# Will this change to a Trainium2 kernel pass its check?

The kernel runs 3 model parts in a row (pythia, gemma, granited) on the 8 cores of one Trainium2 chip. It is written with Tile and Bass and kept as a source tree under src/, which a build step joins into one file. The check builds it, runs it in the instruction-level simulator with the race detector on, and compares the outputs with a reference. The source before the change passes.

## The change

~~~diff
--- a/src/common/exchange.py
+++ b/src/common/exchange.py
@@ -66,8 +66,10 @@
         due = []
         for rank, chip in arms(self.tc):
             if not due:
-                all_sends = [(r, to, mask) for r in range(N_CORES) for to, mask, *_ in sends(r, chip)]
-                due = [sum(engines(route(chip[r], chip[to], m)) for r, to, m in all_sends if to == me) for me in range(N_CORES)]
+                due = [0] * N_CORES
+                for sender in range(N_CORES):
+                    for to, mask, *_ in sends(sender, chip):
+                        due[to] += engines(route(chip[sender], chip[to], mask))
             transfers = []
             for to, mask, dst, src in sends(rank, chip):
                 there = bass.Dst(dst, rid=chip[to].rid, pnc=chip[to].pnc, write_sem=arrived.sem)
@@ -87,7 +89,8 @@
     def to_mate(self, dst, src, landing):
         self.direct(lambda rank, chip: [(rank ^ 1, None, dst(rank), src(rank))], landing)
     def pair(self, slots, src, landing):
-        self.direct(lambda rank, chip: [(to, m, slots[rank & 1], src) for to, m in ((rank ^ 1, 0x00FF), (rank, 0xFF00))], landing)
+        two = lambda rank: ((rank ^ 1, 0x00FF), (rank, 0xFF00))
+        self.direct(lambda rank, chip: [(to, mask, slots[rank & 1], src) for to, mask in two(rank)], landing)
     def root(self, dst, src, slot):
         n = src.shape[0] // 8
         def sends(rank, chip):
--- a/src/common/matmul.py
+++ b/src/common/matmul.py
@@ -12,6 +12,8 @@
         nc.tensor.matmul(out, stationary, moving, start=n == 0, stop=n == len(pairs) - 1)
         if n in pauses:
             yield
+def blockwise(nc, out, stationary, moving, first, last):
+    return nc.tensor.matmul(out, stationary, moving, start=first, stop=last, skip_group_check=True)
 def transposes(nc, outs, sources, ident):
     for out, source in zip(outs, sources, strict=True):
         ins = nc.tensor.transpose(out, source, ident)
@@ -26,7 +28,7 @@
 def row_to_all(k, ps, row):
     k.nc.tensor.matmul(ps, k.consts.ones_row[:], row, start=True, stop=True)
 def copy(nc, engine, out, source):
-    return nc.vector.tensor_copy(out, source) if engine == "v" else nc.scalar.copy(out, source)
+    return nc.vector.tensor_copy(out, source) if engine == "dve" else nc.scalar.copy(out, source)
 def keep_warm(k, zeros, n, cols=512):
     ps = k.bank("warm", [P, cols])
     for _ in range(n):
--- a/src/common/norms.py
+++ b/src/common/norms.py
@@ -12,13 +12,13 @@
     k.nc.scalar.activation(root, mean, ACTF.Sqrt, bias=k.consts.column(eps)[:])
     k.nc.vector.reciprocal(out, root)
 def gain(nc, engine, out, values, scale, bias=None):
-    if engine == "s":
+    if engine == "act":
         if bias is None:
             nc.scalar.mul(out, values, scale)
         else:
             nc.scalar.activation(out=out, in_=values, func=ACTF.Identity, scale=scale, bias=bias)
         return
-    unit = nc.vector if engine == "v" else nc.gpsimd
+    unit = nc.vector if engine == "dve" else nc.gpsimd
     if bias is None:
         unit.tensor_scalar_mul(out, values, scale)
     else:
--- a/src/common/reduce.py
+++ b/src/common/reduce.py
@@ -26,7 +26,8 @@
         nc, ident = k.nc, k.consts.ident
         self.k, self.block, self.recv = k, block, recv
         fold = k.map.tile(region, "fold", [P, TOKENS], F32)
-        nc.vector.tensor_reduce(out=fold[:], in_=ident[:].rearrange("p (b m) -> p m b", m=TOKENS), axis=AXIS.X, op=ALU.add)
+        by_token = ident[:].rearrange("p (b m) -> p m b", m=TOKENS)
+        nc.vector.tensor_reduce(out=fold[:], in_=by_token, axis=AXIS.X, op=ALU.add)
         self.select = k.map.tile(region, "select", [P, N_CORES, TOKENS])
         nc.vector.tensor_copy(self.select[:], fold[:].unsqueeze(1).to_broadcast([P, N_CORES, TOKENS]))
         self.spread = k.map.tile(region, "spread", [P, P])
--- a/src/gemma/heads.py
+++ b/src/gemma/heads.py
@@ -13,11 +13,11 @@
     k.ex_kv = open_block(k, "gemma_kv", [*k.k_raw, *k.v], 4, 4)
 def first_tile(k):
     one_plus(k, k.ga, k.ga_raw[:])
-    transpose_x(k, 0, range(3), "v")
+    transpose_x(k, 0, range(3), "dve")
     input_stats(k, 0)
 def first_pair(k):
-    transpose_x(k, 1, (0, 1), "v")
-    transpose_x(k, 1, (2,), "s")
+    transpose_x(k, 1, (0, 1), "dve")
+    transpose_x(k, 1, (2,), "act")
     input_stats(k, 1)
     input_scale(k, 0)
 def k_and_v(k):
@@ -27,8 +27,8 @@
     run(project_v(k, 0))
 def second_pair(k):
     for t in (2, 3):
-        transpose_x(k, t, (0, 1), "v")
-        transpose_x(k, t, (2,), "s")
+        transpose_x(k, t, (0, 1), "dve")
+        transpose_x(k, t, (2,), "act")
         if t == 2:
             run(k.rot0)
     input_stats(k, 2)
--- a/src/gemma/oproj.py
+++ b/src/gemma/oproj.py
@@ -40,14 +40,14 @@
     ps_rest = transposed(k, "x1T", [16, 2, P], [rest[:, j, :] for j in range(2)])
     a, b = k.x1T[t]
     for j in range(2):
-        gain(nc, "v", a[:, j, :], ps[:, j, :], k.gm[:, j : j + 1])
+        gain(nc, "dve", a[:, j, :], ps[:, j, :], k.gm[:, j : j + 1])
     k.ex_h.everyone(k.h_main[t][:].rearrange("p (R j) q -> p R j q", j=2), a[:], "R p j q -> S p R j q")
     for j in range(2):
         k.last_x1T = nc.vector.tensor_scalar_mul(b[:, j, :], ps_rest[:, j, :], k.gr[:, j : j + 1])
     k.ex_h.everyone(k.h_rest[t][:], b[:], "R i j q -> S (R i) j q")
 def mlp_scale(k, t):
     r = scale(k, t, "x")
-    gain(k.nc, "v", k.diag[:], k.consts.ident32[:], r)
+    gain(k.nc, "dve", k.diag[:], k.consts.ident32[:], r)
     yield
     ps = k.bank("r2", [P, P])
     k.nc.tensor.matmul(ps[:], k.consts.ones32[:], k.diag[:], start=True, stop=True)
--- a/src/gemma/qkv.py
+++ b/src/gemma/qkv.py
@@ -13,7 +13,7 @@
     nc = k.nc
     for i in range(2):
         for t in (2 * u, 2 * u + 1):
-            gain(nc, "v", k.rot[:, i, t, :], k.rot_raw[:, i, t, :], k.ra[:, t : t + 1])
+            gain(nc, "dve", k.rot[:, i, t, :], k.rot_raw[:, i, t, :], k.ra[:, t : t + 1])
     yield
     ps = transposed(k, "rot", [P, 4, P], [k.rot[:, i, 2 * u + t, :] for i in range(2) for t in range(2)])
     cos, sin = (ps[:, 2 * i : 2 * i + 2, :].rearrange("p t q -> p (t q)") for i in range(2))
@@ -45,7 +45,7 @@
         if i == 0:
             yield
     for i in range(2):
-        gain(k.nc, "s", k.v_mine[u][:, i, :], ps[:, i, :], k.ra[:, 2 * u + i : 2 * u + i + 1])
+        gain(k.nc, "act", k.v_mine[u][:, i, :], ps[:, i, :], k.ra[:, 2 * u + i : 2 * u + i + 1])
     k.ex_kv.pair([k.v[u][:, h, :, :] for h in range(2)], k.v_mine[u][:], k.v[u])
 def project_q(k, t):
     ps, cols = k.bank("q", [P, 2, P]), slice(P * (t % 2), P * (t % 2) + P)
--- a/src/granited/attention.py
+++ b/src/granited/attention.py
@@ -1,5 +1,5 @@
 from src.common.base import ACTF, ALU, BF16, F32
-from src.common.matmul import accumulate
+from src.common.matmul import accumulate, blockwise
 from src.common.order import apart
 from src.common.softmax import exp_rows, row_shift
 from src.common.vector import add_scaled
@@ -9,20 +9,20 @@
 def act(k, name, shape, dtype=BF16):
     return k.map.turn("act", name, shape, dtype, n=1)
 def qkv_matmuls(k, xg, wq, wkv, between):
-    mm, ps = k.nc.tensor.matmul, k.bank("mm", [128, 3, BATCH])
+    ps = k.bank("mm", [128, 3, BATCH])
     for c in range(KCH):
         for j in range(2):
-            mm(ps[:, j, :], wq[:, c, 128 * j : 128 * j + 128], xg[:, c, :], start=c == 0 and j == 0, stop=c == KCH - 1, skip_group_check=True)
+            w = wq[:, c, 128 * j : 128 * j + 128]
+            blockwise(k.nc, ps[:, j, :], w, xg[:, c, :], c == 0 and j == 0, c == KCH - 1)
     mid = between()
     accumulate(k.nc, ps[:, 2, :], [(wkv[:, c, :], xg[:, c, :]) for c in range(KCH)], first=False, skip_group_check=True)
     return ps, mid
 def rotate(k, qkv):
-    mm = k.nc.tensor.matmul
     ps = k.bank("mm", [128, GRP, BATCH])
     ps_k = k.bank("small", [128, BATCH])
     for g in range(GRP):
-        mm(ps[:, g, :], k.const["rot_q%d" % (g % 2)][:], qkv[:, g // 2, :], start=g == 0, stop=True, skip_group_check=True)
-    k.last_rotated = mm(ps_k[:], k.const["rot_k"][:], qkv[:, 2, :], start=True, stop=True)
+        blockwise(k.nc, ps[:, g, :], k.const[f"rot_q{g % 2}"][:], qkv[:, g // 2, :], g == 0, True)
+    k.last_rotated = accumulate(k.nc, ps_k[:], [(k.const["rot_k"][:], qkv[:, 2, :])])
     return ps, ps_k
 def scores(k):
     qx, kt, ps = k.const["qx"], k.const["kt"], k.bank("s", [128, 2, 512])
@@ -31,10 +31,8 @@
             for c in range(2):
                 b, rows = 8 * j + i, slice(64 * c, 64 * c + 64)
                 lo = 32 * b - 4 * i
-                k.nc.tensor.matmul(
-                    ps[32 * j : 32 * j + 32, c, 0:129], qx[rows, lo : lo + 32], kt[rows, b, 0:129],
-                    start=i == 0, stop=i == 7, skip_group_check=True,
-                )
+                out = ps[32 * j : 32 * j + 32, c, 0:129]
+                blockwise(k.nc, out, qx[rows, lo : lo + 32], kt[rows, b, 0:129], i == 0, i == 7)
     return ps
 def projections(k, l, xt, gain, wkv, beside_norm):
     v, s, c = k.nc.vector, k.nc.scalar, k.const
@@ -83,10 +81,9 @@
                 for j in range(4):
                     b1, c4 = 4 * j + i, 2 * h + cc
                     lo = 32 * b1 - 8 * i
-                    k.nc.tensor.matmul(
-                        mix[32 * j : 32 * j + 32, :], ptx[:, 2 * cc + h, lo : lo + 32], vc[:, b1, E * c4 : E * c4 + E],
-                        start=cc == 0 and h == 0 and i == 0, stop=cc == 1 and h == 1 and i == 3, skip_group_check=True,
-                    )
+                    probs, values = ptx[:, 2 * cc + h, lo : lo + 32], vc[:, b1, E * c4 : E * c4 + E]
+                    first, last = (cc, h, i) == (0, 0, 0), (cc, h, i) == (1, 1, 3)
+                    blockwise(k.nc, mix[32 * j : 32 * j + 32, :], probs, values, first, last)
     return mix
 def attention(k, l, xt, gain, wkv, beside_norm=lambda: None, beside_scores=lambda: None):
     v, s, t = k.nc.vector, k.nc.scalar, k.nc.tensor
@@ -112,7 +109,8 @@
     mt = k.bank("mm", [64, 128], BF16)
     gate = t.transpose(mt[:], mixn[:], k.consts.ident[:])
     send = k.map.turn("act", "mix_send", [64, 2, 2 * BATCH])
-    v.tensor_copy(send[:].rearrange("p g0 (g1 b) -> p g0 g1 b", g1=2), mt[:].rearrange("p (b g1 g0) -> p g0 g1 b", g1=2, g0=2))
+    by_group = mt[:].rearrange("p (b g1 g0) -> p g0 g1 b", g1=2, g0=2)
+    v.tensor_copy(send[:].rearrange("p g0 (g1 b) -> p g0 g1 b", g1=2), by_group)
     k.loads.advance(gate)
     mg = k.recv["mg", l % 2]
     k.ex.all_gather(lambda rank: [(mg[64 * g0 : 64 * g0 + 64, rank, :], send[:, g0, :]) for g0 in range(2)], mg, 32)
--- a/src/granited/consts.py
+++ b/src/granited/consts.py
@@ -1,5 +1,5 @@
-from src.common.base import ALU, BF16
-from src.common.matmul import transposes
+from src.common.base import BF16
+from src.common.matmul import blockwise, transposes
 from src.common.vector import add_scaled
 from src.granited.config import BATCH, D, E, KCH, LAYERS
 def load_small(k):
@@ -33,12 +33,12 @@
     v.memset(one[:], 1.0)
     turn = k.bank("small", [128, 2])
     for i in range(2):
-        nc.tensor.matmul(turn[:, i : i + 1], wide[:, i].rearrange("o q n -> o (q n)"), one[:], start=True, stop=True, skip_group_check=True)
+        blockwise(nc, turn[:, i : i + 1], wide[:, i].rearrange("o q n -> o (q n)"), one[:], True, True)
     v.tensor_scalar_mul(cs[:], turn[:], 0.125)
     for q in (1, 3):
         rows = slice(32 * q, 32 * q + 32)
         v.tensor_scalar_mul(cs[rows, 1:2], cs[rows, 1:2], -1.0)
-    v.tensor_scalar(out=full[:], in0=c["keep"][:].rearrange("p a b -> p (a b)"), scalar1=cs[:, 0:1], scalar2=None, op0=ALU.mult)
+    v.tensor_scalar_mul(full[:], c["keep"][:].rearrange("p a b -> p (a b)"), cs[:, 0:1])
     swap = c["swap"][:].rearrange("p a b c -> p (a b c)")
     add_scaled(nc, full[:], swap, cs[:, 1:2], full[:])
     v.tensor_copy(c["rot_q0"][0:64], full[0:64])
--- a/src/granited/keys.py
+++ b/src/granited/keys.py
@@ -4,6 +4,7 @@
 from src.granited.config import E, KCH
 from src.granited.loads import of
 BLOCKS = ((0, 0), (0, 1), (1, 0), (1, 1))
+ENGINES = ("dve", "act")
 def key_blocks(k, layer, blocks):
     nc, kt, ident = k.nc, k.const["kt"], k.consts.ident
     (kc,) = of(k, layer, "kc")
@@ -13,12 +14,12 @@
         return transposes(nc, [ps[:, j, :] for j in range(8)], [kc[:, a : a + 128] for a in at], ident[:])
     def empty(ps, t, h):
         dst = kt[:, :, 64 * h : 64 * h + 64].rearrange("p b (q u) -> p b q u", q=4)[:, :, :, 8 * t : 8 * t + 8]
-        return copy(nc, "vs"[h], dst, ps[:].rearrange("p u (b q) -> p b q u", q=4))
+        return copy(nc, ENGINES[h], dst, ps[:].rearrange("p u (b q) -> p b q u", q=4))
     steps = []
     for n, (t, h) in enumerate(blocks):
         last = all(other != h for _, other in blocks[n + 1 :])
         steps.append((
-            lambda ps, t=t, h=h: fill(ps, t, h), ("dve", "act")[h], lambda ps, t=t, h=h: empty(ps, t, h), [kt] * last,
+            lambda ps, t=t, h=h: fill(ps, t, h), ENGINES[h], lambda ps, t=t, h=h: empty(ps, t, h), [kt] * last,
         ))
     bank_pipeline(k.keys_relay, "key_blocks", steps, banks, [kc, ident])
 def join_kv(k, layer):
--- a/src/granited/mlp.py
+++ b/src/granited/mlp.py
@@ -1,5 +1,6 @@
 from src.common.base import ACTF, ALU, BF16, F32
 from src.common.exchange import row_halves
+from src.common.matmul import blockwise
 from src.granited.attention import act
 from src.granited.config import BATCH, KCH, LAYERS
 from src.granited.loads import of
@@ -8,8 +9,8 @@
     ps = k.bank("mm", [128, 2, 128])
     for c in range(KCH):
         for q in range(4):
-            k.nc.tensor.matmul(ps[32 * q : 32 * q + 32], xg[:, c, :], wgu[c // 4][:, :, c % 4, q::4],
-                               start=c == 0, stop=c == KCH - 1, skip_group_check=True)
+            w = wgu[c // 4][:, :, c % 4, q::4]
+            blockwise(k.nc, ps[32 * q : 32 * q + 32], xg[:, c, :], w, c == 0, c == KCH - 1)
         if c == 7:
             mid = between()
     return ps, mid
@@ -45,8 +46,8 @@
     for a, wd in enumerate(of(k, l, "wd0", "wd1")):
         for ch in range(KCH):
             for part in range(2):
-                last = k.nc.tensor.matmul(ps[:, part, :], wd[:, ch, part::2], hg[:, a, BATCH * ch : BATCH * ch + BATCH],
-                                          start=a == 0 and ch == 0 and part == 0, stop=a == 1 and ch == KCH - 1, skip_group_check=True)
+                w, x = wd[:, ch, part::2], hg[:, a, BATCH * ch : BATCH * ch + BATCH]
+                last = blockwise(k.nc, ps[:, part, :], w, x, (a, ch, part) == (0, 0, 0), (a, ch) == (1, KCH - 1))
     if l + 1 < LAYERS:
         k.loads.advance(last)
     return ps
--- a/src/granited/norm.py
+++ b/src/granited/norm.py
@@ -1,4 +1,5 @@
 from src.common.base import ALU, BF16, F32
+from src.common.matmul import accumulate, blockwise
 from src.common.norms import rstd_sqrt
 from src.granited.config import BATCH, D, EPS, KCH
 def small(k, name, cols, dtype=F32):
@@ -7,9 +8,7 @@
     g = k.bank("small", [128, BATCH])
     for c in range(KCH):
         q = c % 4
-        k.nc.tensor.matmul(
-            g[32 * q : 32 * q + 32, :], xt[:, c, :], xt[:, c, :], start=c < 4, stop=c >= KCH - 4, skip_group_check=True
-        )
+        blockwise(k.nc, g[32 * q : 32 * q + 32, :], xt[:, c, :], xt[:, c, :], c < 4, c >= KCH - 4)
     return g
 def scaled_input(k, xt, gain, g, cols):
     v = k.nc.vector
@@ -32,8 +31,7 @@
     return xg, (hi, lo)
 def mean_square(k, parts, spread):
     ms = k.bank("small", [128, parts[0].shape[1]])
-    for i, part in enumerate(parts):
-        k.nc.tensor.matmul(ms[:], spread, part[:], start=i == 0, stop=i == 1)
+    accumulate(k.nc, ms[:], [(spread, part[:]) for part in parts])
     return ms
 def rstd(k, ms):
     root, r = small(k, "root", ms.shape[1]), small(k, "rstd", ms.shape[1])
--- a/src/granited/plan.py
+++ b/src/granited/plan.py
@@ -13,7 +13,8 @@
     m, c, k.streamed = k.map, {}, {}
     k.gain_rows = m.tile("gain_rows", "gain_rows", [2 * LAYERS, D])
     for name, shape in (
-        ("kt", [BATCH, KT_PITCH]), ("angles", [2, 32]), ("mask", [BATCH]), ("ones", [128]), ("rot_q0", [128]), ("rot_q1", [128]), ("rot_k", [128]),
+        ("kt", [BATCH, KT_PITCH]), ("angles", [2, 32]), ("mask", [BATCH]), ("ones", [128]),
+        ("rot_q0", [128]), ("rot_q1", [128]), ("rot_k", [128]),
         ("qx", [BATCH * 32 + 32]), ("ptx", [4, 16 * 32 + 32]), ("keep", [2, 64]),
         ("swap", [2, 2, 32]), ("full", [128]), ("rep_m", [4, BATCH]),
     ):
@@ -22,7 +23,12 @@
     c["cs"] = m.tile("const", "cos_sin", [128, 2], F32)
     k.own = m.tile("const", "x_own", [BATCH, OWN])
     k.const = c
-    shapes = (("mg", "recv", [8, 2 * BATCH]), ("xm", "xm", [KCH, BATCH]), ("hg", "recv", [2, KCH * BATCH]), ("xa", "recv2", [KCH, BATCH]))
-    k.recv = {(name, l): m.tile(region, f"{name}_{l}", [128] + shape) for name, region, shape in shapes for l in range(2)}
+    k.recv = {}
+    for name, region, shape in (
+        ("mg", "recv", [8, 2 * BATCH]), ("xm", "xm", [KCH, BATCH]), ("hg", "recv", [2, KCH * BATCH]),
+        ("xa", "recv2", [KCH, BATCH]),
+    ):
+        for l in range(2):
+            k.recv[name, l] = m.tile(region, f"{name}_{l}", [128] + shape)
     return k
 
--- a/src/granited/residual.py
+++ b/src/granited/residual.py
@@ -7,7 +7,8 @@
 from src.granited.loads import of
 def transpose_own(k):
     ps = k.bank("mm", [128, 2, BATCH], BF16)
-    transposes(k.nc, [ps[:, i, :] for i in range(2)], [k.own[:, i::2] for i in range(2)], k.consts.ident[0:BATCH, 0:BATCH])
+    square = k.consts.ident[0:BATCH, 0:BATCH]
+    transposes(k.nc, [ps[:, i, :] for i in range(2)], [k.own[:, i::2] for i in range(2)], square)
     xr = k.map.turn("recv2", "xr", [128, 2, BATCH], F32)
     k.nc.vector.tensor_copy(xr[:], ps[:])
     return xr
@@ -22,7 +23,8 @@
     send = k.map.turn("act", "x_send", [128, 2 * BATCH])
     flat = lambda t: t[:].rearrange("p a b -> p (a b)")
     add_scaled(k.nc, send[:], flat(ps), 0.5, flat(xr))
-    place = lambda rank, rows: dst[16 * rank + rows.start // 8 : 16 * rank + rows.stop // 8].rearrange("p c b -> p (c b)")
+    flat_dst, at = dst[:].rearrange("p c b -> p (c b)"), lambda rank, row: 16 * rank + row // 8
+    place = lambda rank, rows: flat_dst[at(rank, rows.start) : at(rank, rows.stop)]
     k.ex.all_gather(row_halves(place, send), dst, 32)
     new = k.map.turn("recv2", "xr", [128, 2, BATCH], F32)
     add_scaled(k.nc, new[:], ps[:], 0.5, xr[:])
--- a/src/pythia/attention.py
+++ b/src/pythia/attention.py
@@ -13,7 +13,7 @@
     masked_shift(k.nc, sm[:, 0:n], nmax[:], sc[:, 0:n], k.mask[:, T - n : T], SCALE)
     k.pe[i, h] = k.map.turn("att", "pe", [P, T])
     exp_rows(k.nc, k.pe[i, h][:, 0:n], sm[:, 0:n], nmax[:], negated=True)
-def att_probs_t(k, i, h, engine="v"):
+def att_probs_t(k, i, h, engine="dve"):
     pe = k.pe.pop((i, h))
     ps = transposed(k, "probs", [P, i + 1, P], [pe[:, j * P : (j + 1) * P] for j in range(i + 1)])
     k.pt[i, h] = k.map.turn("att", "pt", [P, NT, P])
@@ -34,7 +34,7 @@
     ready = next((f for f in k.flight if f.stage == "scored" and now - f.at >= 2), None)
     done = next((f for f in k.flight if f.stage == "transposed"), None)
     if ready:
-        att_probs_t(k, *ready.unit, "s")
+        att_probs_t(k, *ready.unit, "act")
         ready.stage = "transposed"
     if unit:
         att_scores(k, *unit)
--- a/src/pythia/head.py
+++ b/src/pythia/head.py
@@ -17,16 +17,16 @@
             qkv_step(k, i, j)
 def pair_group(k, a):
     ps = transpose_group(k, PAIR, a, a + 4)
-    gain_attn(k, PAIR, a, a + 4, ps, "vs")
-    copy_norm(k, PAIR, a, a + 4, ps, "s")
+    gain_attn(k, PAIR, a, a + 4, ps, ("dve", "act"))
+    copy_norm(k, PAIR, a, a + 4, ps, "act")
 def tile_group(k, i, a, b, gains):
     ps = transpose_group(k, (i,), a, b)
-    if gains == "v":
-        copy_norm(k, (i,), a, b, ps, "v")
+    if gains == "dve":
+        copy_norm(k, (i,), a, b, ps, "dve")
         gain_attn_sbuf(k, i, a, b)
     else:
-        gain_attn(k, (i,), a, b, ps, gains)
-        copy_norm(k, (i,), a, b, ps, "v")
+        gain_attn(k, (i,), a, b, ps, (gains,))
+        copy_norm(k, (i,), a, b, ps, "dve")
 def first_tiles(k):
     warm(k, 6)
     stats_begin(k, 0, False)
@@ -41,24 +41,24 @@
     stats_act(k, 1)
     spread_rotary(k)
     stats_dve(k, 1, True, (0,))
-    gain_attn(k, (0,), 0, 2, tr0[0], "v")
+    gain_attn(k, (0,), 0, 2, tr0[0], ("dve",))
     stats_dve(k, 1, True, (1, 2))
     stats_end(k, 1)
     qkv_banks(k, 0)
     steps(k, (0,), range(2))
-    gain_attn(k, (0,), 2, 5, tr0[1], "v")
-    gain_attn(k, (0,), 5, 8, tr0[2], "s")
+    gain_attn(k, (0,), 2, 5, tr0[1], ("dve",))
+    gain_attn(k, (0,), 5, 8, tr0[2], ("act",))
     normalize(k, 1)
     mlp_gains(k)
     for (a, b), ps in zip(GROUPS, tr0):
-        copy_norm(k, (0,), a, b, ps, "s")
+        copy_norm(k, (0,), a, b, ps, "act")
     warm(k, 4)
     steps(k, (0,), range(2, 4))
     tr1 = [transpose_group(k, (1,), a, b) for a, b in GROUPS]
     for (a, b), ps in zip(GROUPS, tr1):
-        gain_attn(k, (1,), a, b, ps, "v")
+        gain_attn(k, (1,), a, b, ps, ("dve",))
     for (a, b), ps in zip(GROUPS, tr1):
-        copy_norm(k, (1,), a, b, ps, "s")
+        copy_norm(k, (1,), a, b, ps, "act")
     qkv_banks(k, 1)
     steps(k, (1,), range(4))
 def head(k):
@@ -82,11 +82,11 @@
     stats_act(k, 3)
     stats_dve(k, 3, True)
     steps(k, PAIR, range(12, 16))
-    tile_group(k, 2, 0, 8, "v")
+    tile_group(k, 2, 0, 8, "dve")
     stats_end(k, 3)
     normalize(k, 3)
     steps(k, PAIR, (16, 17))
-    tile_group(k, 2, 8, 16, "s")
+    tile_group(k, 2, 8, 16, "act")
     steps(k, PAIR, (18, 19))
     k.last_group = transpose_group(k, (2,), 16, 20)
 
--- a/src/pythia/norm.py
+++ b/src/pythia/norm.py
@@ -51,9 +51,9 @@
 def gain_mlp(k, tiles, a, b):
     cols = columns(tiles)
     for j in range(a, b):
-        gain(k.nc, "g", k.hmT[:, j, cols], k.hmT[:, j, cols], k.gm[:, 0, j : j + 1], k.gm[:, 1, j : j + 1])
+        gain(k.nc, "pool", k.hmT[:, j, cols], k.hmT[:, j, cols], k.gm[:, 0, j : j + 1], k.gm[:, 1, j : j + 1])
 def gain_attn_sbuf(k, i, a, b):
     cols = columns((i,))
     for j in range(a, b):
-        gain(k.nc, "v", k.haT[:, j, cols], k.hmT[:, j, cols], k.ga[:, j, 0:1], k.ga[:, j, 1:2])
+        gain(k.nc, "dve", k.haT[:, j, cols], k.hmT[:, j, cols], k.ga[:, j, 0:1], k.ga[:, j, 1:2])
 
--- a/src/pythia/qkv.py
+++ b/src/pythia/qkv.py
@@ -37,7 +37,7 @@
     qkv_bias(k, i, 0)
     qkv_bias(k, i, 1)
     qkv_rotary(k, i)
-def qk_transpose(k, i, engine="v"):
+def qk_transpose(k, i, engine="dve"):
     ps = transposed(k, "qkt", [HD, 2 * HC, P], [k.qk[i][:, j, :] for j in range(2 * HC)])
     copy(k.nc, engine, k.qkT[:HD, :, i * P : (i + 1) * P], ps[:])
 
--- a/src/pythia/second.py
+++ b/src/pythia/second.py
@@ -9,27 +9,27 @@
     return [lambda j=j: qkv_step(k, i, j) for j in range(KD)]
 def tile_two(k, work):
     qkv_evacuate(k, 0)
-    copy_norm(k, (2,), 16, 20, k.last_group, "v")
+    copy_norm(k, (2,), 16, 20, k.last_group, "dve")
     gain_attn_sbuf(k, 2, 16, 20)
     qkv_evacuate(k, 1)
     gain_mlp(k, (2,), 0, KD)
     work.run(5)
     first = transpose_group(k, (3,), 0, 8, "norm3")
-    gain_attn(k, (3,), 0, 8, first, "s")
+    gain_attn(k, (3,), 0, 8, first, ("act",))
     work.run(3)
     third = transpose_group(k, (3,), 16, 20, "norm3")
-    gain_attn(k, (3,), 16, 20, third, "s")
+    gain_attn(k, (3,), 16, 20, third, ("act",))
     work.run(2)
-    qk_transpose(k, 0, "v")
+    qk_transpose(k, 0, "dve")
     work.run(2)
     slot(k, (0, 0))
-    copy_norm(k, (3,), 0, 8, first, "v")
-    copy_norm(k, (3,), 16, 20, third, "v")
+    copy_norm(k, (3,), 0, 8, first, "dve")
+    copy_norm(k, (3,), 16, 20, third, "dve")
     work.run(1)
-    qk_transpose(k, 1, "s")
+    qk_transpose(k, 1, "act")
     slot(k, (0, 1))
     second = transpose_group(k, (3,), 8, 16, "norm3")
-    copy_norm(k, (3,), 8, 16, second, "v")
+    copy_norm(k, (3,), 8, 16, second, "dve")
     for n, unit in enumerate(((0, 2), (0, 3), (1, 0), (1, 1))):
         work.run(2)
         slot(k, unit)
@@ -46,7 +46,7 @@
     mix_transpose(k, 0)
     work.run(3)
     slot(k)
-    qk_transpose(k, 2, "s")
+    qk_transpose(k, 2, "act")
     work.run(2)
     slot(k, (2, 0))
     work.run(3)
--- a/src/pythia/sums.py
+++ b/src/pythia/sums.py
@@ -42,7 +42,8 @@
     b16 = k.map.tile("res", "b16", [P, 2, NCH * OW])
     for j, name in enumerate(("b_o", "b_down")):
         src = k.ins[name][:].rearrange("(c s f) -> c s f", c=NCH, s=N_CORES)[:, bass.ds(rank, 1), :]
-        k.stream.beside(nc.sync, b16[:, j].rearrange("p (c f) -> p c f", c=NCH).unsqueeze(2), src.partition_broadcast(P))
+        dst = b16[:, j].rearrange("p (c f) -> p c f", c=NCH).unsqueeze(2)
+        k.stream.beside(nc.sync, dst, src.partition_broadcast(P))
     bsum = k.map.tile("spare", "bsum", [P, NCH * OW], F32)
     nc.gpsimd.tensor_tensor(out=bsum[:], in0=b16[:, 0], in1=b16[:, 1], op=ALU.add)
     x16, xres = k.map.tile("res", "x16", [P, total]), k.map.tile("res", "xres", [P, total], F32)
--- a/src/pythia/up.py
+++ b/src/pythia/up.py
@@ -24,7 +24,7 @@
     work.run(5)
     slot(k)
     work.run(5)
-    qk_transpose(k, 3, "s")
+    qk_transpose(k, 3, "act")
     work.run(4)
     slot(k, (3, 0))
     work.run(6)
~~~

## Review

The change replaces the engine letters v, s and g by dve, act and pool in several files and moves matmuls into a helper. Which lines in src/ still hold or compare a one-letter engine name?

~~~text
$ grep -rnE '"(v|s|g|vs|sv|vg|gv|sg|vvs|vsv|svs|vss)"' src
src/pythia/norm.py:54:        gain(k.nc, "g", k.hmT[:, j, cols], k.hmT[:, j, cols], k.gm[:, 0, j : j + 1], k.gm[:, 1, j : j + 1])
src/pythia/norm.py:58:        gain(k.nc, "v", k.haT[:, j, cols], k.hmT[:, j, cols], k.ga[:, j, 0:1], k.ga[:, j, 1:2])
src/pythia/head.py:20:    gain_attn(k, PAIR, a, a + 4, ps, "vs")
src/pythia/head.py:21:    copy_norm(k, PAIR, a, a + 4, ps, "s")
src/pythia/head.py:24:    if gains == "v":
src/pythia/head.py:25:        copy_norm(k, (i,), a, b, ps, "v")
src/pythia/head.py:29:        copy_norm(k, (i,), a, b, ps, "v")
src/pythia/head.py:44:    gain_attn(k, (0,), 0, 2, tr0[0], "v")
src/pythia/head.py:49:    gain_attn(k, (0,), 2, 5, tr0[1], "v")
src/pythia/head.py:50:    gain_attn(k, (0,), 5, 8, tr0[2], "s")
src/pythia/head.py:54:        copy_norm(k, (0,), a, b, ps, "s")
src/pythia/head.py:59:        gain_attn(k, (1,), a, b, ps, "v")
src/pythia/head.py:61:        copy_norm(k, (1,), a, b, ps, "s")
src/pythia/head.py:85:    tile_group(k, 2, 0, 8, "v")
src/pythia/head.py:89:    tile_group(k, 2, 8, 16, "s")
src/pythia/plan.py:12:    k.v = m.tile("att", "v", [P, NT, HC, HD + 1])
src/pythia/up.py:27:    qk_transpose(k, 3, "s")
src/pythia/attention.py:16:def att_probs_t(k, i, h, engine="v"):
src/pythia/attention.py:37:        att_probs_t(k, *ready.unit, "s")
src/pythia/qkv.py:40:def qk_transpose(k, i, engine="v"):
src/pythia/second.py:12:    copy_norm(k, (2,), 16, 20, k.last_group, "v")
src/pythia/second.py:18:    gain_attn(k, (3,), 0, 8, first, "s")
src/pythia/second.py:21:    gain_attn(k, (3,), 16, 20, third, "s")
src/pythia/second.py:23:    qk_transpose(k, 0, "v")
src/pythia/second.py:26:    copy_norm(k, (3,), 0, 8, first, "v")
src/pythia/second.py:27:    copy_norm(k, (3,), 16, 20, third, "v")
src/pythia/second.py:29:    qk_transpose(k, 1, "s")
src/pythia/second.py:32:    copy_norm(k, (3,), 8, 16, second, "v")
src/pythia/second.py:49:    qk_transpose(k, 2, "s")
src/gemma/plan.py:27:    k.v = m.tiles("qkv", "v", 2, [P, 2, 2, P])
src/gemma/qkv.py:16:            gain(nc, "v", k.rot[:, i, t, :], k.rot_raw[:, i, t, :], k.ra[:, t : t + 1])
src/gemma/qkv.py:42:    ps = k.bank("v", [P, 2, P])
src/gemma/qkv.py:48:        gain(k.nc, "s", k.v_mine[u][:, i, :], ps[:, i, :], k.ra[:, 2 * u + i : 2 * u + i + 1])
src/gemma/heads.py:16:    transpose_x(k, 0, range(3), "v")
src/gemma/heads.py:19:    transpose_x(k, 1, (0, 1), "v")
src/gemma/heads.py:20:    transpose_x(k, 1, (2,), "s")
src/gemma/heads.py:30:        transpose_x(k, t, (0, 1), "v")
src/gemma/heads.py:31:        transpose_x(k, t, (2,), "s")
src/gemma/oproj.py:43:        gain(nc, "v", a[:, j, :], ps[:, j, :], k.gm[:, j : j + 1])
src/gemma/oproj.py:50:    gain(k.nc, "v", k.diag[:], k.consts.ident32[:], r)
(47 lines in all)
~~~

The forty lines printed for pythia and gemma each appear changed in the diff where they name an engine; seven more lines of the list were cut off. Which lines below src/granited hold a one-letter engine name?

~~~text
$ grep -rnE '"(v|s|g|vs|sv|vg|gv|sg|vvs|vsv|svs|vss)"' src/granited
src/granited/attention.py:28:    qx, kt, ps = k.const["qx"], k.const["kt"], k.bank("s", [128, 2, 512])
src/granited/keys.py:16:        return copy(nc, "vs"[h], dst, ps[:].rearrange("p u (b q) -> p b q u", q=4))
~~~

The lists show letters in granited only at keys.py:16 as engine. Which lines below src/common name an engine by letter or by the words dve, act or pool, and so decide the dispatch?

~~~text
$ grep -rnE '"(v|s|g|vs|dve|act|pool|pe)"|engine' src/common
src/common/handover.py:5:def own_columns(k, engine, copy, dst, rows, width):
src/common/handover.py:6:    copy(dst, rows[:, bass.ds(k.rank(engine) * width, width)])
src/common/layer.py:10:    def rank(self, engine):
src/common/layer.py:11:        if id(engine) not in self.ranks:
src/common/layer.py:12:            self.ranks[id(engine)] = engine.partition_id()
src/common/layer.py:13:        return self.ranks[id(engine)]
src/common/relay.py:3:    def __init__(self, k, name, engines):
src/common/relay.py:6:        self.queues = {"pe": nc.tensor, "dve": nc.vector, "act": nc.scalar}
src/common/relay.py:7:        self.sems = {e: k.tc.alloc_semaphore(f"{name}_{e}") for e in engines}
src/common/relay.py:13:            for engine in self.sems:
src/common/relay.py:14:                if self.counts[engine]:
src/common/relay.py:15:                    self.finished((self.sems[engine], self.counts[engine]), [])
src/common/relay.py:16:    def signal(self, engine, ins):
src/common/relay.py:17:        ins.then_inc(self.sems[engine], 1)
src/common/relay.py:18:        self.counts[engine] += 1
src/common/relay.py:19:        return self.sems[engine], self.counts[engine]
src/common/relay.py:20:    def wait(self, engine, mark):
src/common/relay.py:21:        self.queues[engine].wait_ge(*mark)
src/common/relay.py:27:        for n, (fill, engine, empty, tiles) in enumerate(steps):
src/common/relay.py:30:                relay.wait("pe", out[n - len(banks)])
src/common/relay.py:31:            full = relay.signal("pe", fill(ps))
src/common/relay.py:32:            relay.wait(engine, full)
src/common/relay.py:33:            out.append(relay.signal(engine, empty(ps)))
src/common/routes.py:15:def engines(mask):
src/common/plan.py:64:        "xT": (0, 1, 6), "k": (2,), "v": (3,), "rot": (7,), "q": (4, 5), "scores": (6,), "probs": (1,), "mix": (7,),
src/common/plan.py:68:    "granited": {"s": (6,), "kt": (5, 0), "mm": (1, 2, 3), "small": (4,)},
src/common/matmul.py:28:def copy(nc, engine, out, source):
src/common/matmul.py:29:    return nc.vector.tensor_copy(out, source) if engine == "v" else nc.scalar.copy(out, source)
src/common/exchange.py:3:from src.common.routes import BY_XOR, TO_ROOT, arms, engines, route
src/common/exchange.py:70:                due = [sum(engines(route(chip[r], chip[to], m)) for r, to, m in all_sends if to == me) for me in range(N_CORES)]
src/common/exchange.py:74:                how = dict(dma_engine_mask=route(chip[rank], chip[to], mask))
src/common/exchange.py:81:            own = sum(engines(t.dma_engine_mask) for t in transfers)
src/common/norms.py:14:def gain(nc, engine, out, values, scale, bias=None):
src/common/norms.py:15:    if engine == "s":
src/common/norms.py:21:    unit = nc.vector if engine == "v" else nc.gpsimd
~~~

Letters are compared at matmul.py:29 and norms.py:15 and 21; relay.py:6 keys its queues by word. What do the bodies of accumulate, transposes, copy and the other helpers in matmul.py do with start, stop, skip_group_check and their return value?

~~~text
$ cat -n src/common/matmul.py | sed -n '1,60p'
1	from src.common.base import BF16, P
2	def accumulate(nc, out, pairs, first=True, last=True, **how):
3	    pairs = list(pairs)
4	    for n, (stationary, moving) in enumerate(pairs):
5	        ins = nc.tensor.matmul(
6	            out, stationary, moving, start=first and n == 0, stop=last and n == len(pairs) - 1, **how
7	        )
8	    return ins
9	def accumulating(nc, out, pairs, pauses=()):
10	    pairs = list(pairs)
11	    for n, (stationary, moving) in enumerate(pairs):
12	        nc.tensor.matmul(out, stationary, moving, start=n == 0, stop=n == len(pairs) - 1)
13	        if n in pauses:
14	            yield
15	def transposes(nc, outs, sources, ident):
16	    for out, source in zip(outs, sources, strict=True):
17	        ins = nc.tensor.transpose(out, source, ident)
18	    return ins
19	def transposed(k, use, shape, sources, ident=None):
20	    ps = k.bank(use, shape, BF16)
21	    transposes(k.nc, [ps[:, i, :] for i in range(shape[1])], sources, k.consts.ident[:] if ident is None else ident)
22	    return ps
23	def rows_to_columns(k, ps, rows, square):
24	    for i in range(rows.shape[1]):
25	        k.nc.tensor.matmul(ps[:, i, :], rows[:, i, :], k.consts.ident[square, square], start=True, stop=True)
26	def row_to_all(k, ps, row):
27	    k.nc.tensor.matmul(ps, k.consts.ones_row[:], row, start=True, stop=True)
28	def copy(nc, engine, out, source):
29	    return nc.vector.tensor_copy(out, source) if engine == "v" else nc.scalar.copy(out, source)
30	def keep_warm(k, zeros, n, cols=512):
31	    ps = k.bank("warm", [P, cols])
32	    for _ in range(n):
33	        k.nc.tensor.matmul(ps[:], zeros[:, 0:P], zeros[:, 0:cols], start=True, stop=True)
~~~

accumulate returns its last matmul. In exchange.py, how are due, transfers and the semaphore counts formed?

~~~text
$ cat -n src/common/exchange.py | sed -n '1,80p'
1	import concourse.bass as bass
2	from src.common.base import GROUP, N_CORES
3	from src.common.routes import BY_XOR, TO_ROOT, arms, engines, route
4	RING = 59
5	class Exchange:
6	    def __init__(self, tc):
7	        self.tc, self.blocks = tc, []
8	def open_block(k, name, outs, arrivals, lanes, pile=False):
9	    blocks = k.exchange.blocks
10	    blocks.append(Block(k.exchange.tc, name, outs, arrivals, lanes, pile, first=not blocks))
11	    return blocks[-1]
12	class Block:
13	    def __init__(self, tc, name, outs, arrivals, lanes, pile, first):
14	        self.tc, self.pile = tc, pile
15	        n = RING if first else arrivals + lanes
16	        self.block = tc.collective(replica_groups=GROUP, shared_outs=[o[:] for o in outs], sems=n, stream=name)
17	        self.cc = self.block.__enter__()
18	        slots = list(self.cc.sems)[n - arrivals - lanes :]
19	        self.arrivals, self.lanes = slots[:arrivals], slots[arrivals:]
20	        self.unread = []
21	        self.expected = {}
22	    def arrival(self):
23	        sem = self.arrivals.pop(0)
24	        self.expected[id(sem)] = 0
25	        return sem
26	    def landed(self, sem, acquire):
27	        return self.cc.wait_inc(sem, self.expected.pop(id(sem)), acquire=[a[:] for a in acquire])
28	    def turn(self):
29	        self.lanes.append(self.lanes.pop(0))
30	    def _lane(self):
31	        lane = self.lanes[0]
32	        if not self.pile:
33	            self.turn()
34	            while any(u[0] is lane for u in self.unread):
35	                self.settle_oldest()
36	        return lane
37	    def settle_oldest(self):
38	        lane = self.unread[0][0]
39	        mine = [u for u in self.unread if u[0] is lane]
40	        self.unread = [u for u in self.unread if u[0] is not lane]
41	        count = sum(u[1] for u in mine)
42	        self.cc.wait_inc(lane, count, acquire_for_writing=[u[2] for u in mine], block_collective=True)
43	    def settle(self, keep=0):
44	        while len(self.unread) > keep:
45	            self.settle_oldest()
46	    def release(self, tile):
47	        while any(u[2].tensor.name == tile[:].tensor.name for u in self.unread):
48	            self.settle_oldest()
49	    def _sent(self, lane, count, src):
50	        if self.block is not None:
51	            self.block.__exit__(None, None, None)
52	            self.block = None
53	        self.unread.append((lane, count, src))
54	    def broadcast(self, dst, src, to=None, **pattern):
55	        arrived, lane = to or self.arrivals.pop(0), self._lane()
56	        inc = self.cc.remote_dma_broadcast_einops(dst, src, remote_sem=arrived, local_sem=lane, **pattern)
57	        self._sent(lane, self.tc.nc.gpsimd.remote_dma_broadcast_local_sem_inc, src)
58	        if to is None:
59	            self.cc.wait_inc(arrived, inc, acquire=[dst])
60	        else:
61	            self.expected[id(to)] += inc
62	    def everyone(self, dst, src, pattern):
63	        self.broadcast(dst, src, repeat=pattern)
64	    def direct(self, sends, landing, packets=None):
65	        arrived, lane = self.arrivals.pop(0), self._lane()
66	        due = []
67	        for rank, chip in arms(self.tc):
68	            if not due:
69	                all_sends = [(r, to, mask) for r in range(N_CORES) for to, mask, *_ in sends(r, chip)]
70	                due = [sum(engines(route(chip[r], chip[to], m)) for r, to, m in all_sends if to == me) for me in range(N_CORES)]
71	            transfers = []
72	            for to, mask, dst, src in sends(rank, chip):
73	                there = bass.Dst(dst, rid=chip[to].rid, pnc=chip[to].pnc, write_sem=arrived.sem)
74	                how = dict(dma_engine_mask=route(chip[rank], chip[to], mask))
75	                if packets is None:
76	                    transfers.append(bass.RemoteDMATransfer(srcs=[src], dsts=[there], **how))
77	                else:
78	                    form = bass.DmaForm("packet", rows=packets)
79	                    transfers.append(bass.RemoteDMATransfer(pieces=[([bass.Src(src)], [there])], forms=[form], **how))
80	            self.cc.remote_dma_fused(transfers, local_sem=lane)
~~~

direct computes due once, on the first arm, from the sends of that chip; old and new sum the same terms per receiver. How do lines 80 on use due, and what are pair, root and all_gather?

~~~text
$ cat -n src/common/exchange.py | sed -n '80,140p'
80	            self.cc.remote_dma_fused(transfers, local_sem=lane)
81	            own = sum(engines(t.dma_engine_mask) for t in transfers)
82	            if len(set(due)) > 1 and due[rank]:
83	                self.cc.wait_inc(arrived, due[rank], acquire=[landing[:]])
84	        self._sent(lane, own, src)
85	        if len(set(due)) == 1:
86	            return self.cc.wait_inc(arrived, due[0], acquire=[landing[:]])
87	    def to_mate(self, dst, src, landing):
88	        self.direct(lambda rank, chip: [(rank ^ 1, None, dst(rank), src(rank))], landing)
89	    def pair(self, slots, src, landing):
90	        self.direct(lambda rank, chip: [(to, m, slots[rank & 1], src) for to, m in ((rank ^ 1, 0x00FF), (rank, 0xFF00))], landing)
91	    def root(self, dst, src, slot):
92	        n = src.shape[0] // 8
93	        def sends(rank, chip):
94	            mask = [e for e in range(16) if TO_ROOT[rank // 4] >> e & 1]
95	            return [(0, 1 << e, slot(rank)[n * i : n * i + n], src[n * i : n * i + n]) for i, e in enumerate(mask)]
96	        self.direct(sends, dst, n)
97	    def all_gather(self, halves, landing, packets):
98	        def sends(rank, chip):
99	            pairs = [(to, BY_XOR[chip[to].pnc ^ chip[rank].pnc]) for to in range(N_CORES)]
100	            return [(to, 1 << e, *half) for to, two in pairs for e, half in zip(two, halves(rank))]
101	        self.direct(sends, landing, packets)
102	def row_halves(place, src):
103	    n = src.shape[0] // 2
104	    return lambda rank: [(place(rank, rows), src[rows]) for rows in (slice(0, n), slice(n, 2 * n))]
~~~

In residual.py, what are dst, row_halves and place, and does any line rely on dst being sliced as a tile rather than as a view?

~~~text
$ cat -n src/granited/residual.py | sed -n '1,50p'
1	from src.common.base import BF16, F32
2	from src.common.exchange import open_block, row_halves
3	from src.common.handover import store
4	from src.common.matmul import accumulate, transposes
5	from src.common.vector import add_scaled
6	from src.granited.config import BATCH, D, KCH, OWN
7	from src.granited.loads import of
8	def transpose_own(k):
9	    ps = k.bank("mm", [128, 2, BATCH], BF16)
10	    transposes(k.nc, [ps[:, i, :] for i in range(2)], [k.own[:, i::2] for i in range(2)], k.consts.ident[0:BATCH, 0:BATCH])
11	    xr = k.map.turn("recv2", "xr", [128, 2, BATCH], F32)
12	    k.nc.vector.tensor_copy(xr[:], ps[:])
13	    return xr
14	def project_out(k, l, mg):
15	    ps, (wo,) = k.bank("mm", [128, 2, BATCH]), of(k, l, "wo")
16	    for part in range(2):
17	        pairs = [(wo[:, ch, part::2], mg[:, ch // 2, BATCH * (ch % 2) : BATCH * (ch % 2) + BATCH]) for ch in range(KCH)]
18	        last = accumulate(k.nc, ps[:, part, :], pairs)
19	    k.loads.advance(last)
20	    return ps
21	def add_and_gather(k, ps, xr, dst):
22	    send = k.map.turn("act", "x_send", [128, 2 * BATCH])
23	    flat = lambda t: t[:].rearrange("p a b -> p (a b)")
24	    add_scaled(k.nc, send[:], flat(ps), 0.5, flat(xr))
25	    place = lambda rank, rows: dst[16 * rank + rows.start // 8 : 16 * rank + rows.stop // 8].rearrange("p c b -> p (c b)")
26	    k.ex.all_gather(row_halves(place, send), dst, 32)
27	    new = k.map.turn("recv2", "xr", [128, 2, BATCH], F32)
28	    add_scaled(k.nc, new[:], ps[:], 0.5, xr[:])
29	    return new
30	def open_output(k):
31	    k.out_rows = k.map.tile("rows", "out_rows", [BATCH, D])
32	    k.ex_rows = open_block(k, "granited_rows", [k.out_rows], 1, 1)
33	def finish(k, ps, xr):
34	    nc = k.nc
35	    last = k.map.tile("act", "last", [128, 2, BATCH])
36	    add_scaled(nc, last[:], ps[:], 0.5, xr[:])
37	    rows = k.bank("mm", [BATCH, 2, 128], BF16)
38	    transposes(nc, [rows[:, i, :] for i in range(2)], [last[:, i, :] for i in range(2)], k.consts.ident[:])
39	    fin = k.map.tile("act", "fin", [BATCH, 128, 2])
40	    nc.vector.tensor_copy(fin[:], rows[:].rearrange("b p m -> b m p"))
41	    fin = fin[:].rearrange("b m p -> b (m p)")
42	    place = lambda rank, rows: k.out_rows[rows, OWN * rank : OWN * rank + OWN]
43	    k.ex_rows.all_gather(row_halves(place, fin), k.out_rows, 16)
44	    store(k, nc.sync, slice(0, BATCH), slice(0, D), k.out_rows[:])
~~~

In norm.py of granited, how many parts reach mean_square, whose stop flag was fixed at the second part and now falls on the last?

~~~text
$ cat -n src/granited/norm.py | sed -n '1,55p'
1	from src.common.base import ALU, BF16, F32
2	from src.common.norms import rstd_sqrt
3	from src.granited.config import BATCH, D, EPS, KCH
4	def small(k, name, cols, dtype=F32):
5	    return k.map.turn("small", f"{name}{cols}", [128, cols], dtype)
6	def gram(k, xt):
7	    g = k.bank("small", [128, BATCH])
8	    for c in range(KCH):
9	        q = c % 4
10	        k.nc.tensor.matmul(
11	            g[32 * q : 32 * q + 32, :], xt[:, c, :], xt[:, c, :], start=c < 4, stop=c >= KCH - 4, skip_group_check=True
12	        )
13	    return g
14	def scaled_input(k, xt, gain, g, cols):
15	    v = k.nc.vector
16	    xg = k.map.turn("act", "xg", [128, KCH, BATCH], n=1)
17	    h = KCH // 2
18	    v.tensor_mul(xg[:, :h, :], xt[:, :h, :], gain[:, :h, :])
19	    full = small(k, "diag", BATCH)
20	    if cols == 1:
21	        row = small(k, "dsum", 1)
22	        v.scalar_tensor_tensor(
23	            out=full[:], in0=g[:], scalar=1.0 / D, in1=k.const["mask"][:], op0=ALU.mult, op1=ALU.mult, accum_out=row[:]
24	        )
25	        full = row
26	    else:
27	        v.tensor_mul(full[:], g[:], k.const["mask"][:])
28	    v.tensor_mul(xg[:, h:, :], xt[:, h:, :], gain[:, h:, :])
29	    hi, lo = small(k, "hi", cols, BF16), small(k, "lo", cols, BF16)
30	    v.tensor_copy(hi[:], full[:])
31	    v.tensor_sub(lo[:], full[:], hi[:])
32	    return xg, (hi, lo)
33	def mean_square(k, parts, spread):
34	    ms = k.bank("small", [128, parts[0].shape[1]])
35	    for i, part in enumerate(parts):
36	        k.nc.tensor.matmul(ms[:], spread, part[:], start=i == 0, stop=i == 1)
37	    return ms
38	def rstd(k, ms):
39	    root, r = small(k, "root", ms.shape[1]), small(k, "rstd", ms.shape[1])
40	    rstd_sqrt(k, r[:], root[:], ms[:], EPS)
41	    return r
~~~

scaled_input returns two parts, so mean_square stops on the second as before. In attention.py of granited, do the rewritten matmuls keep operands, order, start and stop?

~~~text
$ cat -n src/granited/attention.py | sed -n '1,70p'
1	from src.common.base import ACTF, ALU, BF16, F32
2	from src.common.matmul import accumulate
3	from src.common.order import apart
4	from src.common.softmax import exp_rows, row_shift
5	from src.common.vector import add_scaled
6	from src.granited.config import BATCH, E, GRP, KCH
7	from src.granited.loads import of
8	from src.granited.norm import gram, mean_square, rstd, scaled_input, small
9	def act(k, name, shape, dtype=BF16):
10	    return k.map.turn("act", name, shape, dtype, n=1)
11	def qkv_matmuls(k, xg, wq, wkv, between):
12	    mm, ps = k.nc.tensor.matmul, k.bank("mm", [128, 3, BATCH])
13	    for c in range(KCH):
14	        for j in range(2):
15	            mm(ps[:, j, :], wq[:, c, 128 * j : 128 * j + 128], xg[:, c, :], start=c == 0 and j == 0, stop=c == KCH - 1, skip_group_check=True)
16	    mid = between()
17	    accumulate(k.nc, ps[:, 2, :], [(wkv[:, c, :], xg[:, c, :]) for c in range(KCH)], first=False, skip_group_check=True)
18	    return ps, mid
19	def rotate(k, qkv):
20	    mm = k.nc.tensor.matmul
21	    ps = k.bank("mm", [128, GRP, BATCH])
22	    ps_k = k.bank("small", [128, BATCH])
23	    for g in range(GRP):
24	        mm(ps[:, g, :], k.const["rot_q%d" % (g % 2)][:], qkv[:, g // 2, :], start=g == 0, stop=True, skip_group_check=True)
25	    k.last_rotated = mm(ps_k[:], k.const["rot_k"][:], qkv[:, 2, :], start=True, stop=True)
26	    return ps, ps_k
27	def scores(k):
28	    qx, kt, ps = k.const["qx"], k.const["kt"], k.bank("s", [128, 2, 512])
29	    for i in range(8):
30	        for j in range(4):
31	            for c in range(2):
32	                b, rows = 8 * j + i, slice(64 * c, 64 * c + 64)
33	                lo = 32 * b - 4 * i
34	                k.nc.tensor.matmul(
35	                    ps[32 * j : 32 * j + 32, c, 0:129], qx[rows, lo : lo + 32], kt[rows, b, 0:129],
36	                    start=i == 0, stop=i == 7, skip_group_check=True,
37	                )
38	    return ps
39	def projections(k, l, xt, gain, wkv, beside_norm):
40	    v, s, c = k.nc.vector, k.nc.scalar, k.const
41	    g = gram(k, xt)
42	    xg, parts = scaled_input(k, xt, gain, g, BATCH)
43	    wkv = beside_norm() or wkv
44	    (wq,) = of(k, l, "wq")
45	    ps, ms = qkv_matmuls(k, xg, wq, wkv, lambda: mean_square(k, parts, c["ones"][:]))
46	    r = rstd(k, ms)
47	    qkv = act(k, "qkv", [128, 3, BATCH])
48	    s.copy(qkv[:], ps[:])
49	    s.preload_act_table(ACTF.Exp)
50	    rot, rot_k = rotate(k, qkv)
51	    if l == 0:
52	        k.loads.advance(k.last_rotated)
53	    v.tensor_mul(
54	        c["qx"][:, 0 : 32 * BATCH].rearrange("p (b f) -> p b f", f=32)[:, :, 0:GRP],
55	        rot[:].rearrange("p g b -> p b g"), r[:].unsqueeze(2).to_broadcast([128, BATCH, GRP]),
56	    )
57	    v.tensor_mul(c["kt"][:, :, 128:129], rot_k[:].unsqueeze(2), r[:].unsqueeze(2))
58	    return qkv, r
59	def new_values(k, qkv, r):
60	    vrep = act(k, "vrep", [128, BATCH, GRP])
61	    spread = lambda t: t.unsqueeze(2).to_broadcast([64, BATCH, GRP])
62	    k.nc.gpsimd.tensor_mul(vrep[64:128], spread(qkv[64:128, 2, :]), spread(r[64:128, :]))
63	    vx = k.bank("small", [128, E], BF16)
64	    k.nc.tensor.transpose(vx[:], vrep[64:128].rearrange("p b g -> p (b g)"), k.consts.ident[64:128, 64:128])
65	    return vx
66	def spread_probs(k, p):
67	    v, s, t, ident, ptx = k.nc.vector, k.nc.scalar, k.nc.tensor, k.consts.ident, k.const["ptx"]
68	    blocks = ptx[:, :, 0 : 16 * 32].rearrange("p a (b f) -> p a b f", f=32)
69	    for cc in range(2):
70	        pt = k.bank("mm", [128, 2, 128], BF16)
~~~

The rewritten loops keep operands, order and flags. In plan.py of granited, does the new loop for k.recv create the tiles in the same order?

~~~text
$ cat -n src/granited/plan.py | sed -n '1,40p'
1	from src.common.arena import Map
2	from src.common.base import F32
3	from src.common.layer import Layer
4	from src.granited.config import BATCH, D, KCH, KT_PITCH, LAYERS, OWN
5	def place(name, layer):
6	    n = layer % 2
7	    fixed = {"wk": "q0", "wv": "q0", "vc": "v1" if layer else "v0"}
8	    two = {"wq": "q%d", "kc": "k%d", "wo": "o%d", "wd0": "d%d0", "wd1": "d%d1"}
9	    two.update({"wgu0": "gu%d0", "wgu1": "gu%d0", "wgu2": "gu%d1", "wgu3": "gu%d1"})
10	    return fixed[name] if name in fixed else two[name] % n
11	def begin(program, ins, out):
12	    k = Layer(program, Map(program.arena, "granited"), ins, out)
13	    m, c, k.streamed = k.map, {}, {}
14	    k.gain_rows = m.tile("gain_rows", "gain_rows", [2 * LAYERS, D])
15	    for name, shape in (
16	        ("kt", [BATCH, KT_PITCH]), ("angles", [2, 32]), ("mask", [BATCH]), ("ones", [128]), ("rot_q0", [128]), ("rot_q1", [128]), ("rot_k", [128]),
17	        ("qx", [BATCH * 32 + 32]), ("ptx", [4, 16 * 32 + 32]), ("keep", [2, 64]),
18	        ("swap", [2, 2, 32]), ("full", [128]), ("rep_m", [4, BATCH]),
19	    ):
20	        c[name] = m.tile("const", name, [128] + shape)
21	    c["wide"], c["one"] = m.tile("const", "wide", [1, 2, 4, 32]), m.tile("const", "one", [1, 1])
22	    c["cs"] = m.tile("const", "cos_sin", [128, 2], F32)
23	    k.own = m.tile("const", "x_own", [BATCH, OWN])
24	    k.const = c
25	    shapes = (("mg", "recv", [8, 2 * BATCH]), ("xm", "xm", [KCH, BATCH]), ("hg", "recv", [2, KCH * BATCH]), ("xa", "recv2", [KCH, BATCH]))
26	    k.recv = {(name, l): m.tile(region, f"{name}_{l}", [128] + shape) for name, region, shape in shapes for l in range(2)}
27	    return k
~~~

The k.recv loop creates tiles in the same order. In norm.py of pythia, how does gain_attn choose among engines when it is given a tuple instead of a string?

~~~text
$ cat -n src/pythia/norm.py | sed -n '30,62p'
30	    k.nc.vector.bn_aggr(out=k.mv[i][:], in_=k.st[i][:])
31	    rstd_exp(k, k.rstd[i][:], k.mv[i][:, 1:2], EPS)
32	def normalize(k, i):
33	    k.xn[i] = k.map.turn("head", "xn", [P, D])
34	    for x, cols in zip(k.x[i], (slice(0, SPLIT), slice(SPLIT, D))):
35	        k.nc.vector.tensor_scalar(
36	            out=k.xn[i][:, cols], in0=x[:], scalar1=k.mv[i][:, 0:1], scalar2=k.rstd[i][:],
37	            op0=ALU.subtract, op1=ALU.mult,
38	        )
39	def columns(tiles):
40	    return slice(tiles[0] * P, (tiles[-1] + 1) * P)
41	def transpose_group(k, tiles, a, b, use="norm"):
42	    xv = [k.xn[i][:].rearrange("t (p k) -> t k p", k=KD) for i in tiles]
43	    ps = transposed(k, use, [P, (b - a) * len(tiles), P], [x[:, j, :] for j in range(a, b) for x in xv])
44	    return ps[:].rearrange("p (k i) q -> p k (i q)", i=len(tiles))
45	def gain_attn(k, tiles, a, b, ps, engines):
46	    for j in range(a, b):
47	        engine = engines[(j - a) % len(engines)]
48	        gain(k.nc, engine, k.haT[:, j, columns(tiles)], ps[:, j - a, :], k.ga[:, j, 0:1], k.ga[:, j, 1:2])
49	def copy_norm(k, tiles, a, b, ps, engine):
50	    copy(k.nc, engine, k.hmT[:, a:b, columns(tiles)], ps)
51	def gain_mlp(k, tiles, a, b):
52	    cols = columns(tiles)
53	    for j in range(a, b):
54	        gain(k.nc, "g", k.hmT[:, j, cols], k.hmT[:, j, cols], k.gm[:, 0, j : j + 1], k.gm[:, 1, j : j + 1])
55	def gain_attn_sbuf(k, i, a, b):
56	    cols = columns((i,))
57	    for j in range(a, b):
58	        gain(k.nc, "v", k.haT[:, j, cols], k.hmT[:, j, cols], k.ga[:, j, 0:1], k.ga[:, j, 1:2])
~~~

gain_attn indexes engines, so a tuple keeps each name whole, where a bare word such as dve would be read letter by letter. Where is add_and_gather called, and is its dst a tile with three axes whose first two after the partition flatten as flat_dst needs?

~~~text
$ grep -rnE 'add_and_gather|k\.recv\[|transpose_own|mean_square\(' src/granited
src/granited/layers.py:11:from src.granited.residual import add_and_gather, finish, open_output, project_out, transpose_own
src/granited/layers.py:30:    k.xr = transpose_own(k)
src/granited/layers.py:40:    k.xr = add_and_gather(k, ps, k.xr, k.recv["xm", l % 2])
src/granited/layers.py:43:    hg = mlp(k, l, k.recv["xm", l % 2], gain)
src/granited/layers.py:48:        k.xt = k.recv["xa", l % 2]
src/granited/layers.py:49:        k.xr = add_and_gather(k, ps, k.xr, k.xt)
src/granited/norm.py:33:def mean_square(k, parts, spread):
src/granited/mlp.py:21:    gu, ms = gate_up(k, xg, of(k, l, "wgu0", "wgu1", "wgu2", "wgu3"), lambda: mean_square(k, parts, spread))
src/granited/mlp.py:38:    hg = k.recv["hg", l % 2]
src/granited/attention.py:45:    ps, ms = qkv_matmuls(k, xg, wq, wkv, lambda: mean_square(k, parts, c["ones"][:]))
src/granited/attention.py:117:    mg = k.recv["mg", l % 2]
src/granited/residual.py:8:def transpose_own(k):
src/granited/residual.py:21:def add_and_gather(k, ps, xr, dst):
~~~

Both uses of add_and_gather pass a tile of k.recv, of shape 128, KCH, BATCH. residual.py:41 and 43 pass the rearranged view fin, whose rows exchange.py:104 then slices; exchange.py:95 slices the destination slot(rank) by rows, but what slot returns was not shown. Row-slicing flat_dst is therefore weighed as likely sound. Does the changed kernel pass the check?

## Verdict

1. The change renames engine letters, moves granited matmuls into a helper and rewrites a few expressions.
2. Engine order: copy (matmul.py:28-29) compares the engine with one name, gain (norms.py:15 and 21) with two; the letters found at their callers are all rewritten in the diff. gain_attn indexes its engines (pythia/norm.py:47), and each changed caller passes a tuple, so no engine moves. keys.py keeps dve and act by h, matching relay.py:6.
3. Semaphore counts: exchange.py:69-70 sums engines(route) per receiver; the new loop adds the same terms to due[to], and the waits at lines 83 and 86 are unchanged.
4. PSUM groups: blockwise passes the same start, stop and skip_group_check. accumulate (matmul.py:2-8) returns its last matmul, so last_rotated survives. scaled_input returns two parts (granited/norm.py:32), so mean_square still stops at the second.
5. Memory: the k.recv loop creates tiles in the same order. flat_dst takes rows 16*rank + row//8, the same bytes as before; the acquire still names dst.
6. The scale in granited/consts.py stays one multiply by cs; the body of tensor_scalar_mul was not read.
7. The risk that weighs most is row-slicing the flattened view as a destination. residual.py:41-43 slices such a view as a source, so it likely holds. It stays formally open, with small weight.

Forecast: passes.

## The check

~~~text
tile_stack_pythia_gemma_granited.py: 50 modules, 2471 lines
Relative error of output 0 in the simulator: 3.905e-03
Relative error of output 1 in the simulator: 6.765e-03
Relative error of output 2 in the simulator: 7.908e-03
1 passed
~~~

## What the pass rests on

The changed kernel passed, so the row-slice of flat_dst held. The rewritten sum in exchange.py direct sets how many arrivals a reader waits for. Where does lib/concourse/tile.py define wait_inc?

~~~text
$ grep -rnE 'def wait_inc|block_collective|SemaphoreRace|cc_sem|acquire_for_writing' lib/concourse/tile.py
(library or docs, not printed)
~~~

The search placed wait_inc at lines 727 to 806 of lib/concourse/tile.py. What does the wait do with the count it is given and with a buffer in acquire?

~~~text
$ cat -n lib/concourse/tile.py | sed -n '727,806p'
(library or docs, not printed)
~~~

What does the changed exchange.py hold at lines 64 to 95, and which line adds the sender's engines to due?

~~~text
$ cat -n src/common/exchange.py | sed -n '64,95p'
64	    def direct(self, sends, landing, packets=None):
65	        arrived, lane = self.arrivals.pop(0), self._lane()
66	        due = []
67	        for rank, chip in arms(self.tc):
68	            if not due:
69	                due = [0] * N_CORES
70	                for sender in range(N_CORES):
71	                    for to, mask, *_ in sends(sender, chip):
72	                        due[to] += engines(route(chip[sender], chip[to], mask))
73	            transfers = []
74	            for to, mask, dst, src in sends(rank, chip):
75	                there = bass.Dst(dst, rid=chip[to].rid, pnc=chip[to].pnc, write_sem=arrived.sem)
76	                how = dict(dma_engine_mask=route(chip[rank], chip[to], mask))
77	                if packets is None:
78	                    transfers.append(bass.RemoteDMATransfer(srcs=[src], dsts=[there], **how))
79	                else:
80	                    form = bass.DmaForm("packet", rows=packets)
81	                    transfers.append(bass.RemoteDMATransfer(pieces=[([bass.Src(src)], [there])], forms=[form], **how))
82	            self.cc.remote_dma_fused(transfers, local_sem=lane)
83	            own = sum(engines(t.dma_engine_mask) for t in transfers)
84	            if len(set(due)) > 1 and due[rank]:
85	                self.cc.wait_inc(arrived, due[rank], acquire=[landing[:]])
86	        self._sent(lane, own, src)
87	        if len(set(due)) == 1:
88	            return self.cc.wait_inc(arrived, due[0], acquire=[landing[:]])
89	    def to_mate(self, dst, src, landing):
90	        self.direct(lambda rank, chip: [(rank ^ 1, None, dst(rank), src(rank))], landing)
91	    def pair(self, slots, src, landing):
92	        two = lambda rank: ((rank ^ 1, 0x00FF), (rank, 0xFF00))
93	        self.direct(lambda rank, chip: [(to, mask, slots[rank & 1], src) for to, mask in two(rank)], landing)
94	    def root(self, dst, src, slot):
95	        n = src.shape[0] // 8
~~~

The docstring of wait_inc says that later accesses to the acquired buffers wait for the announced count. exchange.py:72 adds that count sender by sender. Where does lib/concourse name SemaphoreRace?

~~~text
$ grep -rnE 'SemaphoreRace|semaphore race|Semaphore race' lib/concourse
(library or docs, not printed)
~~~

Do the pages in docs say when the race detector reports SemaphoreRace?

~~~text
$ grep -rnE 'SemaphoreRace|RaceCondition|race detector|ambiguous' docs
(library or docs, not printed)
~~~

The library lines place SemaphoreRace as a kind of RaceCondition in race_detector.pyi line 42, and the docs lines did not say when it fires. Does the run fail with a semaphore race if exchange.py:72 keeps the last sender's engines in place of the sum?

The accumulating assignment at exchange.py:72 makes due the whole number of increments that one receiver gets from every sender. The waits at lines 85 and 88 hold later reads of landing until that count. With a plain assignment an all_gather receiver waits for the engine count of the last transfer, and pair for one of its two masks, while the transfers themselves stay the same. A short wait can then be met by any of several senders' increments, so the reader is no longer ordered behind the remaining arrivals.

~~~diff
--- a/src/common/exchange.py
+++ b/src/common/exchange.py
@@ -69,7 +69,7 @@
                 due = [0] * N_CORES
                 for sender in range(N_CORES):
                     for to, mask, *_ in sends(sender, chip):
-                        due[to] += engines(route(chip[sender], chip[to], mask))
+                        due[to] = engines(route(chip[sender], chip[to], mask))
             transfers = []
             for to, mask, dst, src in sends(rank, chip):
                 there = bass.Dst(dst, rid=chip[to].rid, pnc=chip[to].pnc, write_sem=arrived.sem)
~~~

The build likely succeeds. The run then likely stops with SemaphoreRace on an arrival semaphore whose wait different senders' increments can meet; failing that, a read of landing bytes not yet written.

~~~text
tile_stack_pythia_gemma_granited.py: 50 modules, 2471 lines
E   concourse.bass_interp.WorkerRaceCondition: Worker process crashed during simulation: 1 (exit code 1), 2 (exit code 1), 3 (exit code 1), 5 (exit code 1), 6 (exit code 1), 7 (exit code 1), 8 (exit code 1)
E   Worker 1 raised bass_rust.SemaphoreRace: DVE (I-22555) waits for semaphore $141 collective_16_88 >= 8, which can be met by core 1 (I-6497) (incremented it to 8) and also by core 0 (I-6496) (incremented it to 16): on hardware the wait may pass after either.
E   (The other workers' errors are in this exception's `raised`, and on stderr.)
1 failed
~~~

## Why

In src/common/exchange.py, the changed direct() adds each sender's engines(route(...)) to due[to], the same terms the old list comprehension summed, so wait_inc on the arrival semaphore gets the same count. The changed kernel passed. With += replaced by = at line 72 the run stopped: worker 1 raised SemaphoreRace, its DVE waiting for collective_16_88 >= 8, which core 1's increment to 8 or core 0's to 16 could meet. Those numbers match pair, whose two masks hold eight engines each, so that wait is likely pair's. The runs do not isolate the other edits (engine names, blockwise, flat_dst, the k.recv loop).

In these runs, direct()'s arrival waits counting the engines of all senders held, while counting only the last transfer's left a wait that the increments of either of two cores could meet.

Read before the verdict: src/common/matmul.py:1-60, src/common/exchange.py:1-80, src/common/exchange.py:80-140, src/granited/residual.py:1-50, src/granited/norm.py:1-55, src/granited/attention.py:1-70, src/granited/plan.py:1-40, src/pythia/norm.py:30-62.
